# Will this change to a Trainium2 kernel pass its check?

The kernel runs 3 model parts in a row (gemma1b, dsv2, olmo1) on the 8 cores of one Trainium2 chip. It is written with Tile and Bass and kept as a source tree under src/, which a build step joins into one file. The check builds it, runs it in the instruction-level simulator with the race detector on, and compares the outputs with a reference. The source before the change passes.

## The change

~~~diff
--- a/src/gemma1b/keys.py
+++ b/src/gemma1b/keys.py
@@ -20,23 +20,23 @@
             nc.tensor.wait_ge(act.sem, counts[i])
             last = nc.tensor.matmul(b[0][:, :OWN], c.ones[:, :], m.ksq[:, i, :], start=i == 0, stop=i == 1)
         total = pe.up(last)
-        turned = entry.turn_queries(env, s, m)
         for part in range(2):
             for k in range(TILES):
                 last = nc.tensor.matmul(b[2][:, OWN * part : OWN * part + OWN], m.wv[:, k, 128 * part : 128 * part + 128], m.xgo[:, k, :], start=k == 0, stop=k == TILES - 1)
         values = pe.up(last)
+        turned = entry.turn_queries(env, s, m)
         shared = heads.share(nc, s, m.krs[:], b[7][:, :OWN], of_x)
+        root = heads.factor(nc, s, m.krs[:], b[0][:, :OWN], c.eps[:, 1:2], shared, total)
         first = norms.root(nc, s, m.rs[:], b[7][:, :OWN], c.eps[:, 4:5], (dve, shared), scale=1.0 / 1152)
         prod = m.kprod[:].rearrange("p (a b) t -> p a b t", a=2)
         terms = heads.products(nc, s, m.kraw, c.cs1, prod, raws)
         heads.sums(nc, s, m.kraw, prod, terms)
-        root = heads.factor(nc, s, m.krs[:], b[0][:, :OWN], c.eps[:, 1:2], shared, total)
-        entry.leave_queries(env, s, m, t, 0, turned)
         nc.vector.wait_ge(act.sem, root)
         dve.up(nc.vector.tensor_tensor(m.kvo[:, 0:2, :], m.kraw[:], norms.over_tiles(m.krs[:], 2), ALU.mult))
         nc.vector.wait_ge(act.sem, first)
         nc.vector.wait_ge(pe.sem, values)
         got = b[2][:, : 2 * OWN].rearrange("p (n t) -> p n t", n=2)
         s.free(dve, dve.up(nc.vector.tensor_tensor(m.kvo[:, 2:4, :], got, norms.over_tiles(m.rs[:], 2), ALU.mult)), m.kvo)
-        entry.leave_queries(env, s, m, t, 1, turned)
+        for g in range(2):
+            entry.leave_queries(env, s, m, t, g, turned)
 
~~~

## Review

The diff moves entry.turn_queries, heads.factor and the first entry.leave_queries call within src/gemma1b/keys.py and writes both leave_queries calls as one loop at the end. Which tiles, PSUM banks and semaphores does the whole of this file use around the hunk?

~~~text
$ cat -n src/gemma1b/keys.py | sed -n '1,60p'
1	from src.common import norms
2	from src.common.consts import ALU, gain
3	from src.gemma1b import entry, heads
4	from src.gemma1b.config import EARLY, OWN, TILES
5	def run(env, m, t):
6	    nc, lanes, c, b = env.nc, env.lanes, env.c, env.banks
7	    uses = [m.xgo, m.sq, m.wk0, m.wk1, m.wv, m.kprod, m.kraw, m.ksq, m.krs, m.rs, m.kvo, c.ones, c.gain, c.eps, c.cs1, *b[:4], b[7]]
8	    with lanes.section("gemma.keys", uses + entry.query_uses(env, m, t)) as s:
9	        pe, act, dve = s.pe, s.act, s.dve
10	        s.warm()
11	        ready = []
12	        for bank, part in ((b[1], 0), (b[3], 1)):
13	            for k in range(TILES):
14	                w = m.wk0[:, k, :] if k < EARLY else m.wk1[:, k - EARLY, :]
15	                last = nc.tensor.matmul(bank[:, :OWN], w[:, 128 * part : 128 * part + 128], m.xgo[:, k, :], start=k == 0, stop=k == TILES - 1)
16	            ready.append(pe.up(last))
17	        counts, raws = heads.leave(nc, s, m.ksq, m.kraw, b[1][:, :OWN], b[3][:, :OWN], gain(c, "gemma1b_g_kn"), ready)
18	        of_x = pe.up(norms.total(nc, c.ones, b[7][:, :OWN], lambda k: m.sq[:, k, :], TILES))
19	        for i in range(2):
20	            nc.tensor.wait_ge(act.sem, counts[i])
21	            last = nc.tensor.matmul(b[0][:, :OWN], c.ones[:, :], m.ksq[:, i, :], start=i == 0, stop=i == 1)
22	        total = pe.up(last)
23	        turned = entry.turn_queries(env, s, m)
24	        for part in range(2):
25	            for k in range(TILES):
26	                last = nc.tensor.matmul(b[2][:, OWN * part : OWN * part + OWN], m.wv[:, k, 128 * part : 128 * part + 128], m.xgo[:, k, :], start=k == 0, stop=k == TILES - 1)
27	        values = pe.up(last)
28	        shared = heads.share(nc, s, m.krs[:], b[7][:, :OWN], of_x)
29	        first = norms.root(nc, s, m.rs[:], b[7][:, :OWN], c.eps[:, 4:5], (dve, shared), scale=1.0 / 1152)
30	        prod = m.kprod[:].rearrange("p (a b) t -> p a b t", a=2)
31	        terms = heads.products(nc, s, m.kraw, c.cs1, prod, raws)
32	        heads.sums(nc, s, m.kraw, prod, terms)
33	        root = heads.factor(nc, s, m.krs[:], b[0][:, :OWN], c.eps[:, 1:2], shared, total)
34	        entry.leave_queries(env, s, m, t, 0, turned)
35	        nc.vector.wait_ge(act.sem, root)
36	        dve.up(nc.vector.tensor_tensor(m.kvo[:, 0:2, :], m.kraw[:], norms.over_tiles(m.krs[:], 2), ALU.mult))
37	        nc.vector.wait_ge(act.sem, first)
38	        nc.vector.wait_ge(pe.sem, values)
39	        got = b[2][:, : 2 * OWN].rearrange("p (n t) -> p n t", n=2)
40	        s.free(dve, dve.up(nc.vector.tensor_tensor(m.kvo[:, 2:4, :], got, norms.over_tiles(m.rs[:], 2), ALU.mult)), m.kvo)
41	        entry.leave_queries(env, s, m, t, 1, turned)
~~~

The diff calls heads.share, heads.factor, heads.products and heads.sums, and moves factor ahead of norms.root. What do these functions in src/gemma1b/heads.py read, write, wait for and increment?

~~~text
$ cat -n src/gemma1b/heads.py | sed -n '1,70p'
1	from src.common.consts import ACT, ALU
2	from src.common.norms import root
3	SHARE = 256 * 1e-6 / 1152
4	def leave(nc, s, sq, raw, lo, hi, gains, ready):
5	    squared, raws = [], []
6	    for i, bank in enumerate((lo, hi)):
7	        nc.scalar.wait_ge(s.pe.sem, ready[i])
8	        squared.append(s.act.up(nc.scalar.activation(sq[:, i, :], bank, ACT.Square)))
9	        raws.append(s.act.up(nc.scalar.activation(raw[:, i, :], bank, ACT.Copy, scale=gains[:, i : i + 1])))
10	    return squared, raws
11	def products(nc, s, raw, cs, prod, counts):
12	    dve, out = s.dve, []
13	    for half, other in ((0, 1), (1, 0)):
14	        nc.vector.wait_ge(s.act.sem, counts[half])
15	        dve.up(nc.vector.tensor_tensor(prod[:, half, half, :], raw[:, half, :], cs[:, 0, :], ALU.mult))
16	        out.append(dve.up(nc.vector.tensor_tensor(prod[:, other, half, :], raw[:, half, :], cs[:, 1, :], ALU.mult)))
17	    return out[1] - 1, out[1]
18	def sums(nc, s, out, prod, counts):
19	    nc.vector.wait_ge(s.dve.sem, counts[1])
20	    s.dve.up(nc.vector.tensor_tensor(out[:, 0, :], prod[:, 0, 0, :], prod[:, 0, 1, :], ALU.subtract))
21	    return s.dve.up(nc.vector.tensor_tensor(out[:, 1, :], prod[:, 1, 1, :], prod[:, 1, 0, :], ALU.add))
22	def share(nc, s, out, of_x, ready):
23	    nc.vector.wait_ge(s.pe.sem, ready)
24	    return s.dve.up(nc.vector.tensor_scalar(out, of_x, SHARE, None, ALU.mult))
25	def factor(nc, s, out, of_head, bias, shared, ready):
26	    nc.vector.wait_ge(s.dve.sem, shared)
27	    nc.vector.wait_ge(s.pe.sem, ready)
28	    both = s.dve.up(nc.vector.tensor_tensor(out, out, of_head, ALU.add))
29	    return root(nc, s, out, out, bias, (s.dve, both))
~~~

The diff moves entry.turn_queries and entry.leave_queries. Where are these and norms.root defined, and which lines call the moved functions?

~~~text
$ grep -rnE 'turn_queries|leave_queries|def root|def over_tiles|heads\.factor|heads\.share|keys\.[a-z_]+\(' src
src/gemma1b/queries.py:26:        shared = heads.share(nc, s, m.rq[:ROWS, :], b[3][:ROWS, 2:4], total)
src/gemma1b/queries.py:27:        heads.factor(nc, s, m.rq[:ROWS, :], b[3][:ROWS, 0:2], c.eps[:ROWS, 1:2], shared, total)
src/gemma1b/entry.py:33:def turn_queries(env, s, m):
src/gemma1b/entry.py:35:def leave_queries(env, s, m, t, g, turned):
src/gemma1b/keys.py:23:        turned = entry.turn_queries(env, s, m)
src/gemma1b/keys.py:28:        shared = heads.share(nc, s, m.krs[:], b[7][:, :OWN], of_x)
src/gemma1b/keys.py:33:        root = heads.factor(nc, s, m.krs[:], b[0][:, :OWN], c.eps[:, 1:2], shared, total)
src/gemma1b/keys.py:34:        entry.leave_queries(env, s, m, t, 0, turned)
src/gemma1b/keys.py:41:        entry.leave_queries(env, s, m, t, 1, turned)
src/schedule.py:64:        g_keys.run(env, g, t)
src/schedule.py:95:    d_keys.prepare(env, d)
src/schedule.py:126:        d_keys.rotary(env, d)
src/schedule.py:129:        d_keys.run(env, d)
src/common/norms.py:8:def root(nc, s, out, bank, bias, ready, scale=1.0):
src/common/norms.py:14:def over_tiles(ap, tiles):
~~~

The looks showed products waiting on act.sem, sums waiting on dve.sem for the products, and factor (heads.py 25-29) incrementing dve.sem for ACT's root. In the old order factor follows sums; in the new one it precedes them, so kvo's read of kraw (keys.py 36) may lose its order. Other hazards are bank or tile sharing with the moved query work. What does entry.py, found by the grep, access and wait for?

~~~text
$ cat -n src/gemma1b/entry.py | sed -n '1,60p'
1	from concourse import bass
2	from src.common import norms
3	from src.common.arena import half
4	from src.common.consts import ALU, EPS
5	from src.gemma1b.config import OWN, ROWS, TILES
6	def own_rows(ins, m, pid):
7	    return m.xo, ins["gemma1b_x"].rearrange("(j c) d -> c j d", c=8)[bass.ds(pid, 1), :, :].rearrange("o j d -> (o j) d"), m.xo[:OWN, :]
8	def query_rows(ins, m, pid):
9	    mine = ins["gemma1b_x"].rearrange("(s g p) d -> s p g d", s=2, p=ROWS)[bass.ds(pid % 2, 1), :, :, :]
10	    return m.xq, mine.rearrange("o p g d -> (o p) g d"), m.xq[:ROWS, :, :]
11	def _turned(nc, s, bank, rows, tokens, ident):
12	    spread = rows.rearrange("t (p k) -> t k p", k=TILES)
13	    for k in range(TILES):
14	        last = nc.tensor.transpose(half(bank)[:, tokens * k : tokens * k + tokens], spread[:, k, :], ident)
15	    return s.pe.up(last), half(bank)[:, : tokens * TILES].rearrange("p (n t) -> p n t", n=TILES)
16	def own(env, m, t):
17	    nc, c, b = env.nc, env.c, env.banks
18	    with env.lanes.section("gemma.own", [m.xo, m.xgo, m.sq, t.norm, t.norm32, c.ident, c.ones, c.eps, b[6]]) as s:
19	        dve = s.dve
20	        nc.vector.memset(c.ones[:], 1.0)
21	        for i, value in enumerate(EPS):
22	            nc.vector.memset(c.eps[:, i : i + 1], value)
23	        full, x = _turned(nc, s, b[6], m.xo[:OWN, :], OWN, c.ident[:OWN, :OWN])
24	        got = dve.up(nc.vector.tensor_scalar(t.norm32[:], t.norm[:], 1.0, None, ALU.add))
25	        nc.vector.wait_ge(dve.sem, got)
26	        nc.vector.wait_ge(s.pe.sem, full)
27	        xg = dve.up(nc.vector.tensor_tensor(m.xgo[:], x, norms.over_tokens(t.norm32[:], OWN), ALU.mult))
28	        nc.scalar.wait_ge(dve.sem, xg)
29	        s.act.up(norms.squares(nc, m.sq[:], x))
30	        s.free(dve, xg, m.xgo, t.norm32)
31	def query_uses(env, m, t):
32	    return [m.xq, m.xgq, m.sqq, t.norm32, env.c.ident, env.banks[4], env.banks[5]]
33	def turn_queries(env, s, m):
34	    return [_turned(env.nc, s, env.banks[4 + g], m.xq[:ROWS, g, :], ROWS, env.c.ident[:ROWS, :ROWS]) for g in range(2)]
35	def leave_queries(env, s, m, t, g, turned):
36	    nc, (full, x) = env.nc, turned[g]
37	    at = slice(ROWS * g, ROWS * g + ROWS)
38	    nc.vector.wait_ge(s.pe.sem, full)
39	    xg = s.dve.up(nc.vector.tensor_tensor(m.xgq[:, :, at], x, norms.over_tokens(t.norm32[:], ROWS), ALU.mult))
40	    nc.scalar.wait_ge(s.dve.sem, xg)
41	    s.act.up(norms.squares(nc, m.sqq[:, :, at], x))
42	    if g:
43	        s.free(s.dve, xg, m.xgq)
44	def residual(env, m):
45	    nc, c, b = env.nc, env.c, env.banks
46	    with env.lanes.section("gemma.residual", [m.xo, m.xt, c.ident, b[7]]) as s:
47	        for k in range(TILES):
48	            last = nc.tensor.transpose(half(b[7])[:, 48 * k : 48 * k + 48], m.xo[:OWN, 128 * k : 128 * k + 128], c.ident[:OWN, :OWN])
49	        own = s.pe.up(last)
50	        nc.vector.wait_ge(s.pe.sem, own)
51	        s.dve.up(nc.vector.tensor_copy(m.xt[:].rearrange("p n t -> p (n t)"), half(b[7])[:, 0:432]))
~~~

heads.factor returns norms.root, whose definition the grep placed at src/common/norms.py line 8. On which engine does it run, and on which count does it wait before it increments act.sem?

~~~text
$ cat -n src/common/norms.py | sed -n '1,30p'
1	from src.common.consts import ACT
2	def squares(nc, out, src):
3	    return nc.scalar.activation(out, src, ACT.Square)
4	def total(nc, ones, bank, sq, tiles):
5	    for k in range(tiles):
6	        last = nc.tensor.matmul(bank, ones[:, :], sq(k), start=k == 0, stop=k == tiles - 1)
7	    return last
8	def root(nc, s, out, bank, bias, ready, scale=1.0):
9	    line, count = ready
10	    nc.scalar.wait_ge(line.sem, count)
11	    log = s.act.up(nc.scalar.activation(out, bank, ACT.Ln, bias=bias, scale=scale))
12	    nc.scalar.wait_ge(s.act.sem, log)
13	    return s.act.up(nc.scalar.activation(out, out, ACT.Exp, scale=-0.5))
14	def over_tiles(ap, tiles):
15	    return ap.unsqueeze(1).to_broadcast([ap.shape[0], tiles, ap.shape[1]])
16	def over_tokens(ap, tokens):
17	    return ap.unsqueeze(2).to_broadcast([ap.shape[0], ap.shape[1], tokens])
~~~

The kvo read of kraw at keys.py line 36 depends on s.dve, dve.up and the section that lanes.section opens in keys.py line 8. Where in src/common are these lane helpers defined?

~~~text
$ grep -rnE 'def (section|up|free|warm|wait|lane)|class |then_inc|sem_clear|drain' src/common
src/common/arena.py:5:class Arena:
src/common/stream.py:1:class Stream:
src/common/stream.py:13:            self.tc.nc.gpsimd.nop().then_inc(self.left, 1)
src/common/stream.py:27:                queue.dma_start(dst[0] if dst else tensor[:], source).then_inc(sem, 16)
src/common/order.py:2:class Engine:
src/common/order.py:5:    def wait_ge(self, sem, count):
src/common/order.py:28:class Engines:
src/common/order.py:35:class Line:
src/common/order.py:42:    def up(self, ins):
src/common/order.py:43:        ins.then_inc(self.sem, 1)
src/common/order.py:49:class Section:
src/common/order.py:60:    def free(self, line, count, *tensors):
src/common/order.py:67:    def warm(self):
src/common/order.py:86:class Lanes:
src/common/order.py:91:    def section(self, name, uses):
src/common/env.py:5:class Env:
src/common/exchange.py:4:class Round:
~~~

Two DVE instructions in order, sums writing kraw and kvo reading it, may or may not be ordered by the queue alone. Which places in docs/ say what the race detector asks of two instructions on the same engine?

~~~text
$ grep -rnE 'same.engine|same queue|program order|in.order|pipelin|race detector' docs
(library or docs, not printed)
~~~

The docs grep pointed to docs/trainium-docs/engines/02-vector-engine.md, lines 313 to 354. For trn2 in its default, relaxed ordering mode, the page reports certain stale reads where one DVE op read what the op directly before it wrote and no semaphore stood between them; a semaphore, one DVE op in between or the strict ordering mode removed them. It says that raw bass has to write the semaphore of such a dependency by hand. What does it say of the DVE pairs here, above all sums writing kraw and kvo reading it?

~~~text
$ cat -n docs/trainium-docs/engines/02-vector-engine.md | sed -n '311,366p'
(library or docs, not printed)
~~~

The grep found wait_ge, up, free and section in src/common/order.py. Do they add or remove a wait beside those printed?

~~~text
$ cat -n src/common/order.py | sed -n '1,80p'
1	ENGINES = {"pe": "tensor", "act": "scalar", "dve": "vector", "pool": "gpsimd"}
2	class Engine:
3	    def __init__(self, engines, line, engine):
4	        self.engines, self.line, self.engine, self.waits = engines, line, engine, []
5	    def wait_ge(self, sem, count):
6	        if self.engines.section:
7	            self.waits.append((sem, count))
8	        else:
9	            self.engine.wait_ge(sem, count)
10	    def flush(self):
11	        for sem, count in self.waits:
12	            self.engine.wait_ge(sem, count)
13	        self.waits = []
14	    def __getattr__(self, name):
15	        op = getattr(self.engine, name)
16	        section = self.engines.section
17	        if not section or not callable(op):
18	            return op
19	        def call(*args, **kwargs):
20	            first, self.waits = self.waits[:1], self.waits[1:]
21	            self.flush()
22	            ins = op(*args, **kwargs)
23	            for sem, count in first:
24	                ins.wait_op(sem, count, "sem-ge")
25	            section.lines[self.line].touch(ins, [*args, *kwargs.values()])
26	            return ins
27	        return call if name not in ("lower_ap", "preload_act_table_set") else op
28	class Engines:
29	    def __init__(self, nc):
30	        self.nc, self.section = nc, None
31	        for line, name in ENGINES.items():
32	            setattr(self, name, Engine(self, line, getattr(nc, name)))
33	    def __getattr__(self, name):
34	        return getattr(self.nc, name)
35	class Line:
36	    def __init__(self, sem):
37	        self.sem, self.n = sem, 0
38	        self.order, self.open, self.last = {}, [], {}
39	    def touch(self, ins, operands):
40	        self.order[ins.ins.name] = at = len(self.order)
41	        self.open += [(at, x.tensor.name) for x in operands if hasattr(x, "tensor")]
42	    def up(self, ins):
43	        ins.then_inc(self.sem, 1)
44	        self.n += 1
45	        at = self.order.get(ins.ins.name, -1)
46	        self.last |= {name: self.n for i, name in self.open if i <= at}
47	        self.open = [(i, name) for i, name in self.open if i > at]
48	        return self.n
49	class Section:
50	    def __init__(self, tc, engines, name, sems, uses):
51	        self.tc, self.engines, self.name, self.uses, self.done = tc, engines, name, list(uses), {}
52	        self.lines = {e: Line(sems[e]) for e in ENGINES}
53	        self.early = set()
54	    def __enter__(self):
55	        self.pe, self.act, self.dve, self.pool = self.lines.values()
56	        self.ctx = self.tc.tile_critical(name=self.name, done=self.done)
57	        self.ctx.__enter__()
58	        self.engines.section = self
59	        return self
60	    def free(self, line, count, *tensors):
61	        self.done.setdefault((line.sem, count), []).extend(t[:] for t in tensors)
62	        self.early |= {id(t) for t in tensors}
63	    def release(self, *tensors):
64	        for line in self.lines.values():
65	            if line.n:
66	                self.free(line, line.n, *tensors)
67	    def warm(self):
68	        self.pool.up(self.tc.nc.gpsimd.nop())
69	    def __exit__(self, *exc):
70	        self.engines.section = None
71	        if exc[0] is None:
72	            for name in ENGINES.values():
73	                getattr(self.engines, name).flush()
74	            for t in self.uses:
75	                if id(t) in self.early:
76	                    continue
77	                name = t[:].tensor.name
78	                users = [line for line in self.lines.values() if name in line.last]
79	                for line in users or [line for line in self.lines.values() if line.n]:
80	                    self.done.setdefault((line.sem, line.last.get(name, line.n)), []).append(t[:])
~~~

The page's model of held instructions turns on the start quadrants of operands, and order.py lines 5-26 add no wait beyond the written ones. With factor before products, the count behind root no longer follows sums. Where in lib/concourse is the treatment of a same-engine read after write by the detector decided?

~~~text
$ grep -rnE 'same.engine|[Rr]ace.detector|def held|detect_race' lib/concourse
(library or docs, not printed)
~~~

Whether kvo's read of kraw is held turns on start partitions, and the bank hazards turn on placement. Where are kraw, kprod, krs, kvo and xgq allocated, with which shapes, and who else uses them?

~~~text
$ grep -rnE '\b(kraw|kprod|krs|kvo|xgq|sqq)\b' src
src/gemma1b/queries.py:6:    uses = [m.xgq, m.sqq, m.wq, m.qprod, m.qraw, m.qsq, m.qt, m.rq, c.ones, c.gain, c.eps, c.csq, b[6], b[1], b[3]]
src/gemma1b/queries.py:12:                last = nc.tensor.matmul(bank[:, :Q], m.wq[:, k, 128 * part : 128 * part + 128], m.xgq[:, k, :], start=k == 0, stop=k == TILES - 1)
src/gemma1b/queries.py:21:                nc.tensor.matmul(b[3][:ROWS, 2 + g : 3 + g], m.sqq[:, k, rows], c.ones[:, 0:1], start=k == 0, stop=k == TILES - 1)
src/gemma1b/plan.py:18:    "kprod": (A + 6624, [128, 4, 48], F32),
src/gemma1b/plan.py:20:    "krs": (A + 7584, [128, 48], F32),
src/gemma1b/plan.py:21:    "kvo": (A + 7776, [128, 4, 48], BF16),
src/gemma1b/plan.py:25:    "sqq": (W + 73920, [128, 9, 192], BF16),
src/gemma1b/plan.py:26:    "xgq": (A + 20544, [128, 9, 192], BF16),
src/gemma1b/plan.py:39:    "kraw": (A + 27456, [128, 2, 48], F32),
src/gemma1b/entry.py:32:    return [m.xq, m.xgq, m.sqq, t.norm32, env.c.ident, env.banks[4], env.banks[5]]
src/gemma1b/entry.py:39:    xg = s.dve.up(nc.vector.tensor_tensor(m.xgq[:, :, at], x, norms.over_tokens(t.norm32[:], ROWS), ALU.mult))
src/gemma1b/entry.py:41:    s.act.up(norms.squares(nc, m.sqq[:, :, at], x))
src/gemma1b/entry.py:43:        s.free(s.dve, xg, m.xgq)
src/gemma1b/keys.py:7:    uses = [m.xgo, m.sq, m.wk0, m.wk1, m.wv, m.kprod, m.kraw, m.ksq, m.krs, m.rs, m.kvo, c.ones, c.gain, c.eps, c.cs1, *b[:4], b[7]]
src/gemma1b/keys.py:17:        counts, raws = heads.leave(nc, s, m.ksq, m.kraw, b[1][:, :OWN], b[3][:, :OWN], gain(c, "gemma1b_g_kn"), ready)
src/gemma1b/keys.py:28:        shared = heads.share(nc, s, m.krs[:], b[7][:, :OWN], of_x)
src/gemma1b/keys.py:30:        prod = m.kprod[:].rearrange("p (a b) t -> p a b t", a=2)
src/gemma1b/keys.py:31:        terms = heads.products(nc, s, m.kraw, c.cs1, prod, raws)
src/gemma1b/keys.py:32:        heads.sums(nc, s, m.kraw, prod, terms)
src/gemma1b/keys.py:33:        root = heads.factor(nc, s, m.krs[:], b[0][:, :OWN], c.eps[:, 1:2], shared, total)
src/gemma1b/keys.py:36:        dve.up(nc.vector.tensor_tensor(m.kvo[:, 0:2, :], m.kraw[:], norms.over_tiles(m.krs[:], 2), ALU.mult))
src/gemma1b/keys.py:40:        s.free(dve, dve.up(nc.vector.tensor_tensor(m.kvo[:, 2:4, :], got, norms.over_tiles(m.rs[:], 2), ALU.mult)), m.kvo)
src/schedule.py:65:        r.gather(0, g.kvo[:])
~~~

The grep in lib/ found, among other files, the stub lib/concourse/race_detector.pyi, while plan.py line 39 gives kraw 128 partitions, so likely no quadrant change holds kvo. Does that stub say whether Vector order alone, or only semaphores, orders a same-engine read after a write?

~~~text
$ grep -rnE 'engine|order|held|pipeline|RAW|read.after' lib/concourse/race_detector.pyi
(library or docs, not printed)
~~~

The stub did not state the rule for same-engine reads after writes; its lines 45-46 name unordered accesses of one PSUM bank by two engines within one 32-partition quadrant. The Vector page is the ground for the kraw pair. Bank accesses of heads.factor and entry.leave_queries keep written waits (heads.py 26-27, entry.py 38-41). Does the check report the kraw read at keys.py 36?

## Verdict

1. The change puts heads.factor before heads.products and heads.sums, and moves turn_queries behind the value matmuls and the first leave_queries behind both kvo writes, where the second already stood.
2. sums writes m.kraw on DVE (heads.py 20-21); the kvo multiply at keys.py 36 reads it on DVE. Before, factor's DVE add followed sums, ACT's Ln waited for its count (heads.py 28-29, norms.py 10), and keys.py 35 waited for the resulting Exp. That chain proved sums complete.
3. Now the add precedes products and sums, so root and first cover neither. kvo directly follows the second write with no DVE wait; order.py 5-26 only places written waits. The Vector page says that raw bass has to write by hand the semaphore of a data dependency within one engine, and its model of held instructions turns on start quadrants. kraw, kprod, krs and kvo have 128 partitions (plan.py 18-21, 39), so likely nothing holds it.
4. Bank 7: share reads it, ACT waits for shared. Bank 0: factor waits for total. Banks 4 and 5: DVE waits for full, ACT for xg (entry.py 38-41). Bank 2: DVE waits for values. These stay ordered.
5. Deadlock: total needs only ACT counts from leave, and the later waits look backwards in each queue. The first root on ACT now follows factor, and DVE waits for root before it. No cycle is seen.
6. Open: the detector's own same-engine rule was not printed. The missing wait on kraw weighs most: data race.

Forecast: data race.

## The check

~~~text
tile_stack_gemma1b_dsv2_olmo1.py: 48 modules, 1950 lines
E   concourse.bass_interp.WorkerRaceCondition: Worker process crashed during simulation: 1 (exit code 1), 2 (exit code 1), 3 (exit code 1), 4 (exit code 1), 5 (exit code 1), 6 (exit code 1), 7 (exit code 1), 8 (exit code 1)
E   Worker 1 raised bass_rust.RaceCondition: Single-core race (core 0)
E   READ(timed_kernel/gemma_kraw_147) without proper synchronization with prior op WRITE(timed_kernel/gemma_kraw_147) which is DVE instruction #23, but this READ is only synchronized with DVE instructions through #22.
E   Prior Instruction I-483 : DVE TensorTensor wait:S[lane_dve0]>=8 out=[dt.float32@timed_kernel/gemma_kraw_147_set:[[96, 128], [1, 48]]] in=[dt.float32@timed_kernel/gemma_kprod_126_set:[[192, 128], [1, 48]], dt.float32@timed_kernel/gemma_kprod_126_set+48:[[192, 128], [1, 48]]] op=AluOpType.subtract  update:S[lane_dve0]++1 layer=timed_kernel
E   Current Instruction I-485 : DVE TensorTensor wait:S[lane_act0]>=6 out=[dt.bfloat16@timed_kernel/gemma_kvo_129_set:[[192, 128], [1, 96]]] in=[dt.float32@timed_kernel/gemma_kraw_147_set:[[96, 128], [1, 96]], dt.float32@timed_kernel/gemma_krs_128_set:[[48, 128], [0, 2], [1, 48]]] op=AluOpType.mult  update:S[lane_dve0]++1 layer=timed_kernel
E   Prior WRITE AP: PhysicalAccessPattern(ap=[[96, 128], [1, 48]], offset=0, dtype=dt.float32, dynamic_ap_info=None, memref='timed_kernel/gemma_kraw_147', memsetref='timed_kernel/gemma_kraw_147_set', shape_register=None, bass_ap=None)
E   Current READ AP: PhysicalAccessPattern(ap=[[96, 128], [1, 96]], offset=0, dtype=dt.float32, dynamic_ap_info=None, memref='timed_kernel/gemma_kraw_147', memsetref='timed_kernel/gemma_kraw_147_set', shape_register=None, bass_ap=None)
E   Shadow view of prior WRITE:103
E   Shadow view of current READ:179
E   Prior Instruction Traceback:
E     File "test_sim_stack_gemma1b_dsv2_olmo1.py", line 1161, in test_tile_stack_gemma1b_dsv2_olmo1
E       _rtest()
E     File "test_sim_stack_gemma1b_dsv2_olmo1.py", line 867, in test_tile_stack_gemma1b_dsv2_olmo1
E       _ret = tile_stack_gemma1b_dsv2_olmo1_kernel(tc, ins, outs)
E     File "src/main.py:17, in tile_stack_gemma1b_dsv2_olmo1_kernel
E       schedule__run(tc, {name: ap for name, ap in ins.items()}, outs, stack)
E     File "src/schedule.py:44, in schedule__run
E       schedule__gemma_attention(env, g, d, t)
E     File "src/schedule.py:64, in schedule__gemma_attention
E       gemma1b_keys__run(env, g, t)
E     File "src/gemma1b/keys.py:33, in gemma1b_keys__run
E       gemma1b_heads__sums(nc, s, m.kraw, prod, terms)
E     File "src/gemma1b/heads.py:20, in gemma1b_heads__sums
E       s.dve.up(nc.vector.tensor_tensor(out[:, 0, :], prod[:, 0, 0, :], prod[:, 0, 1, :], common_consts__ALU.subtract))
E     File "src/common/order.py:22, in call
E       ins = op(*args, **kwargs)
E   Current Instruction Traceback:
E     File "test_sim_stack_gemma1b_dsv2_olmo1.py", line 1161, in test_tile_stack_gemma1b_dsv2_olmo1
E       _rtest()
E     File "test_sim_stack_gemma1b_dsv2_olmo1.py", line 867, in test_tile_stack_gemma1b_dsv2_olmo1
E       _ret = tile_stack_gemma1b_dsv2_olmo1_kernel(tc, ins, outs)
E     File "src/main.py:17, in tile_stack_gemma1b_dsv2_olmo1_kernel
E       schedule__run(tc, {name: ap for name, ap in ins.items()}, outs, stack)
E     File "src/schedule.py:44, in schedule__run
E       schedule__gemma_attention(env, g, d, t)
E     File "src/schedule.py:64, in schedule__gemma_attention
E       gemma1b_keys__run(env, g, t)
E     File "src/gemma1b/keys.py:35, in gemma1b_keys__run
E       dve.up(nc.vector.tensor_tensor(m.kvo[:, 0:2, :], m.kraw[:], common_norms__over_tiles(m.krs[:], 2), common_consts__ALU.mult))
E     File "src/common/order.py:22, in call
E       ins = op(*args, **kwargs)
E   caused by RuntimeError: in instruction I-485: OpDebugInfo(OpDebugInfoData { op_name: None, tensorizer_id: None, filename: Some("tile_stack_gemma1b_dsv2_olmo1.py"), lineno: Some(86), bass_funcname: Some("common_order__Engine.__getattr__.<locals>.call"), kernel_name: Some("test_tile_stack_gemma1b_dsv2_olmo1:timed_kernel"), 
E   (The other workers' errors are in this exception's `raised`, and on stderr.)
1 failed
~~~

## Finding the cause

The check answered yes: kvo reads kraw at keys.py 35 ordered only through DVE instruction 22, after sums wrote it. The lane_dve0 wait of the subtract in sums is 8, though share, factor's add and four products give 1 + 1 + 4 = 6. How does order.py, read to line 80, number a section's counts?

~~~text
$ cat -n src/common/order.py | sed -n '80,115p'
80	                    self.done.setdefault((line.sem, line.last.get(name, line.n)), []).append(t[:])
81	            for line in self.lines.values():
82	                assert not line.open, (self.name, line.open)
83	                if line.n:
84	                    self.done.setdefault((line.sem, line.n), [])
85	        return self.ctx.__exit__(*exc)
86	class Lanes:
87	    RING = 4
88	    def __init__(self, tc, engines):
89	        self.tc, self.engines, self.turn = tc, engines, 0
90	        self.sets = [{e: tc.alloc_semaphore(f"lane_{e}{i}") for e in ENGINES} for i in range(self.RING)]
91	    def section(self, name, uses):
92	        sems = self.sets[self.turn % self.RING]
93	        self.turn += 1
94	        return Section(self.tc, self.engines, name, sems, uses)
~~~

The message places the read at line 35 of keys.py as changed. Which exact lines stand between heads.sums and that kvo multiply, and is a name free there for the count that sums returns?

~~~text
$ cat -n src/gemma1b/keys.py | sed -n '22,42p'
22	        total = pe.up(last)
23	        for part in range(2):
24	            for k in range(TILES):
25	                last = nc.tensor.matmul(b[2][:, OWN * part : OWN * part + OWN], m.wv[:, k, 128 * part : 128 * part + 128], m.xgo[:, k, :], start=k == 0, stop=k == TILES - 1)
26	        values = pe.up(last)
27	        turned = entry.turn_queries(env, s, m)
28	        shared = heads.share(nc, s, m.krs[:], b[7][:, :OWN], of_x)
29	        root = heads.factor(nc, s, m.krs[:], b[0][:, :OWN], c.eps[:, 1:2], shared, total)
30	        first = norms.root(nc, s, m.rs[:], b[7][:, :OWN], c.eps[:, 4:5], (dve, shared), scale=1.0 / 1152)
31	        prod = m.kprod[:].rearrange("p (a b) t -> p a b t", a=2)
32	        terms = heads.products(nc, s, m.kraw, c.cs1, prod, raws)
33	        heads.sums(nc, s, m.kraw, prod, terms)
34	        nc.vector.wait_ge(act.sem, root)
35	        dve.up(nc.vector.tensor_tensor(m.kvo[:, 0:2, :], m.kraw[:], norms.over_tiles(m.krs[:], 2), ALU.mult))
36	        nc.vector.wait_ge(act.sem, first)
37	        nc.vector.wait_ge(pe.sem, values)
38	        got = b[2][:, : 2 * OWN].rearrange("p (n t) -> p n t", n=2)
39	        s.free(dve, dve.up(nc.vector.tensor_tensor(m.kvo[:, 2:4, :], got, norms.over_tiles(m.rs[:], 2), ALU.mult)), m.kvo)
40	        for g in range(2):
41	            entry.leave_queries(env, s, m, t, g, turned)
~~~

The order.py lines showed that sections take lane semaphores in a ring of 4 and number counts from zero, so the printed 8 against 6 likely comes from Tile's shift for an earlier section. The keys.py lines showed no wait on dve.sem between sums and the kvo multiply, and the name summed is unused in them. Does a wait for the count that sums returns cure the reported read?

The detector names the kvo multiply (keys.py 35, I-485) reading kraw while ordered only after DVE instruction 22; the write in question is instruction 23, the subtract in heads.sums (heads.py 20). The kvo multiply waits for act.sem >= 6: leave raises it by 4 (heads.py 8-9), root by 2 (norms.py 11 and 13). That root waits for factor's add (heads.py 28-29). Before the change the add came after sums in the DVE queue, so its count proved both kraw writes complete. The change put heads.factor at line 29, ahead of products and sums at lines 32-33, and the return value of sums, the count of its second write, is unused, as it was before the change. Nothing else between lines 33 and 35 waits on dve.sem.

~~~diff
--- a/src/gemma1b/keys.py
+++ b/src/gemma1b/keys.py
@@ -30,7 +30,8 @@
         first = norms.root(nc, s, m.rs[:], b[7][:, :OWN], c.eps[:, 4:5], (dve, shared), scale=1.0 / 1152)
         prod = m.kprod[:].rearrange("p (a b) t -> p a b t", a=2)
         terms = heads.products(nc, s, m.kraw, c.cs1, prod, raws)
-        heads.sums(nc, s, m.kraw, prod, terms)
+        summed = heads.sums(nc, s, m.kraw, prod, terms)
+        nc.vector.wait_ge(dve.sem, summed)
         nc.vector.wait_ge(act.sem, root)
         dve.up(nc.vector.tensor_tensor(m.kvo[:, 0:2, :], m.kraw[:], norms.over_tiles(m.krs[:], 2), ALU.mult))
         nc.vector.wait_ge(act.sem, first)
~~~

The check likely passes. The kvo multiply will wait for the second kraw write on dve.sem and for root on act.sem, and both awaited increments stand ahead of it, so no cycle arises. The moved factor, roots and query work keep their new places. A further fault hidden behind the first race is the remaining risk.

~~~text
tile_stack_gemma1b_dsv2_olmo1.py: 48 modules, 1951 lines
Relative error of output 0 in the simulator: 4.981e-03
Relative error of output 1 in the simulator: 6.575e-03
Relative error of output 2 in the simulator: 7.441e-03
1 passed
~~~

## Why

In src/gemma1b/keys.py the change moved heads.factor ahead of heads.products and heads.sums. The kvo multiply reads m.kraw, which sums writes, and waits on act.sem for root, whose Ln waits for the count of factor's DVE add. With the add behind sums, that count also covered the kraw writes; ahead of sums it did not. The changed kernel failed with RaceCondition: the kraw read was synchronized only through DVE instruction #22, and the subtract at heads.py line 20 is #23. A wait on dve.sem for the count that sums returns, with the moved calls left in place, made the check pass. In these runs the kraw read held where its waits led back to the second sums write or a later DVE instruction, and failed where they reached only DVE instructions before sums' writes.

Read before the verdict: src/gemma1b/keys.py:1-60, src/gemma1b/heads.py:1-70, src/gemma1b/entry.py:1-60, src/common/norms.py:1-30, docs/trainium-docs/engines/02-vector-engine.md:311-366, src/common/order.py:1-80.
